# Will this change to a Trainium2 kernel pass its check?

The kernel runs 3 model parts in a row (opt, t5dec, granited) on the 8 cores of one Trainium2 chip. It is written with Tile and Bass and kept as a source tree under src/, which a build step joins into one file. The check builds it, runs it in the instruction-level simulator with the race detector on, and compares the outputs with a reference. The source before the change passes.

## The change

~~~diff
--- a/src/common/pipeline.py
+++ b/src/common/pipeline.py
@@ -1,25 +1,19 @@
 class Pipeline:
     def __init__(self, kit):
         self.kit, self.sections = kit, 0
-        self.full, self.act, self.dve = (kit.tc.alloc_semaphore(f"pipe_{n}") for n in ("full", "act", "dve"))
-    def run(self, groups, outs, out, reads):
-        kit, nc, n = self.kit, self.kit.nc, len(groups)
-        banks = [kit.arena.acc() for _ in range(min(3, n))]
-        empty = lambda g: (self.act, g // 2 + 1) if g % 2 == 0 else (self.dve, g // 2 + 1)
-        done = {(self.full, n): reads, (self.act, (n + 1) // 2): [*banks, out], (self.dve, n // 2): [*banks, out]}
+        self.full, *self.empty = (kit.tc.alloc_semaphore(f"pipe_{n}") for n in ("full", "act", "dve"))
+    def bank(self, terms, view, out, reads):
+        kit, nc, turn = self.kit, self.kit.nc, self.sections % 2
+        acc, empty = kit.arena.acc(), self.empty[turn]
         self.sections += 1
-        with kit.tc.tile_critical(name=f"pipeline{self.sections}", done=done):
-            for g, terms in enumerate(groups):
-                bank = banks[g % len(banks)]
-                if g >= len(banks):
-                    nc.tensor.wait_ge(*empty(g - len(banks)))
-                for a, (l, r) in enumerate(terms):
-                    last = kit.mm(bank[:], l, r, a == 0, a == len(terms) - 1)
-                last.then_inc(self.full, 1)
-                if g % 2 == 0:
-                    nc.scalar.wait_ge(self.full, g + 1)
-                    nc.scalar.copy(out=outs[g], in_=bank[:]).then_inc(self.act, 1)
-                else:
-                    nc.vector.wait_ge(self.full, g + 1)
-                    nc.vector.tensor_copy(out=outs[g], in_=bank[:]).then_inc(self.dve, 1)
+        with kit.tc.tile_critical(name=f"bank{self.sections}", done={(self.full, 1): reads, (empty, 1): [acc, out]}):
+            for a, (l, r) in enumerate(terms):
+                last = kit.mm(acc[:], l, r, a == 0, a == len(terms) - 1)
+            last.then_inc(self.full, 1)
+            if turn:
+                nc.vector.wait_ge(self.full, 1)
+                nc.vector.tensor_copy(out=view, in_=acc[:]).then_inc(empty, 1)
+            else:
+                nc.scalar.wait_ge(self.full, 1)
+                nc.scalar.copy(out=view, in_=acc[:]).then_inc(empty, 1)
 
--- a/src/common/residual.py
+++ b/src/common/residual.py
@@ -8,10 +8,10 @@
     yield kit.rows.free
     k = kit.rows.take()
     y = arena.tile("row", [grp.total, 2048], BF16, k)
-    for n in range(0, 4, 2):
-        cols = [slice(c * 512, (c + 1) * 512) for c in (n, n + 1)]
-        kit.pipeline.run([[(a, b[:, c]) for a, b in zip(m, w)] for c in cols], [y[:, c] for c in cols], y, reads)
-        if n == 0:
+    for n in range(4):
+        cols = slice(n * 512, (n + 1) * 512)
+        kit.pipeline.bank([(a, b[:, cols]) for a, b in zip(m, w)], y[:, cols], y, reads)
+        if n < 3:
             yield Soon(0.0)
     rows = kit.boxes.rows(c)
     kit.exchange.scatter(rows, y[:], ROWS)
--- a/src/common/weave.py
+++ b/src/common/weave.py
@@ -26,8 +26,22 @@
             except StopIteration:
                 self.tasks.remove(task)
                 item = None
+            f = task.gen.gi_frame
+            nm = task.gen.gi_code.co_name + (str(f.f_locals.get("c", getattr(f.f_locals.get("grp", None), "name", ""))) if f else "")
+            self.log = getattr(self, "log", [])
+            self.log.append((self.now, self.kit.pe - before, nm, item if not callable(item) else "cond"))
             self.now += self.kit.pe - before
             task.soon = isinstance(item, Soon)
+            if not self.tasks:
+                prev = None
+                for a, b, n, i in self.log:
+                    if prev and prev[2] == n and b > 0 and a - prev[1] < 0.01: prev[1] = a + b
+                    else:
+                        if prev and prev[1] - prev[0] > 0: print(f"W {prev[0]:7.1f} {prev[1]:7.1f} {prev[2]}")
+                        prev = [a, a + b, n]
+                for a, b, n, i in self.log:
+                    if n in ("chain2", "critical", "taskb"): print(f"V {a:.1f} {b:.2f} {n} {i}")
+                print(f"W end {self.now:.1f} pe {self.kit.pe:.1f}")
             task.cond, task.ready = (item, self.now) if callable(item) else (None, self.now + (item or 0.0))
 class Permits:
     def __init__(self, n):
~~~

## Review

The diff replaces Pipeline.run by Pipeline.bank and calls kit.arena.acc() once per section. Which lines of src/ call the pipeline, the accumulator allocator or tile_critical, and does any caller of run remain outside the diff?

~~~text
$ grep -rnE 'pipeline|Pipeline|acc\(|tile_critical|alloc_semaphore|\.pe\b' src
src/schedule.py:9:from src.common.pipeline import Pipeline
src/schedule.py:30:        kit.weaver, kit.stream, kit.pipeline = Weaver(kit), Stream(kit), Pipeline(kit)
src/common/norm.py:9:    ps = arena.acc()
src/common/kit.py:22:        self.pe = 0.0
src/common/kit.py:27:        self.pe += max(0.03, columns * 0.000513) * (4 if rhs.dtype == F32 else 1)
src/common/kit.py:31:        self.pe += max(0.03, n * 0.000513)
src/common/arena.py:24:    def acc(self):
src/common/stream.py:10:        self.lanes = [kit.tc.alloc_semaphore(f"lane{n}") for n in range(3)]
src/common/stream.py:65:        with self.kit.tc.tile_critical(name=f"load{self.loads}", done={(lane, 16 * len(moves)): [tile]}) as section:
src/common/weave.py:23:            before = self.kit.pe
src/common/weave.py:29:            self.now += self.kit.pe - before
src/common/attend.py:31:    mix = arena.acc()
src/common/pipeline.py:1:class Pipeline:
src/common/pipeline.py:4:        self.full, self.act, self.dve = (kit.tc.alloc_semaphore(f"pipe_{n}") for n in ("full", "act", "dve"))
src/common/pipeline.py:7:        banks = [kit.arena.acc() for _ in range(min(3, n))]
src/common/pipeline.py:11:        with kit.tc.tile_critical(name=f"pipeline{self.sections}", done=done):
src/common/residual.py:13:        kit.pipeline.run([[(a, b[:, c]) for a, b in zip(m, w)] for c in cols], [y[:, c] for c in cols], y, reads)
src/common/residual.py:28:    ps = kit.arena.acc()
src/t5dec/self_attention.py:10:        acc = arena.acc()
src/t5dec/memory.py:20:        acc = arena.acc()
src/t5dec/memory.py:25:        acc = arena.acc()
src/t5dec/ffn.py:10:        acc = arena.acc()
src/t5dec/cross_attention.py:11:    acc = arena.acc()
src/t5dec/cross_attention.py:35:        mixed = arena.acc()[half(h % 2), :P]
src/opt/attention.py:16:        acc = arena.acc()
src/opt/ffn.py:10:        acc = arena.acc()
src/granited/consts.py:40:        ps = kit.arena.acc()
src/granited/attention.py:6:    acc = arena.acc()
src/granited/attention.py:13:    turned = arena.acc()
src/granited/attention.py:51:    acc = arena.acc()
src/granited/attention.py:57:    joined = arena.acc()
src/granited/ffn.py:8:        acc = arena.acc()
src/granited/residual.py:28:    ps = arena.acc()
src/granited/residual.py:37:    acc = kit.arena.acc()
~~~

The grep lists one caller of run, src/common/residual.py:13, which the diff replaces, and src/common/arena.py:24 defines acc. How many PSUM slots stand behind acc, and how do arena tiles get placed?

~~~text
$ cat -n src/common/arena.py | sed -n '1,60p'
1	from concourse import bass
2	from src.common.kit import BF16, F32, P
3	BANK = 2048
4	ACC, SCORE, TURN = (0, 1, 2), (3, 5), (7,)
5	class Arena:
6	    def __init__(self, kit, stack, plan):
7	        tc = kit.tc
8	        self.sbuf = stack.enter_context(tc.tile_pool(name="arena", bufs=1))
9	        self.psum = stack.enter_context(tc.tile_pool(name="banks", bufs=1, space=bass.MemoryType.PSUM))
10	        self.plan, self.count = plan, {}
11	    def next(self, ring, slots):
12	        n = self.count[ring] = self.count.get(ring, -1) + 1
13	        return n % slots
14	    def place(self, name, offset, shape, dtype):
15	        return self.sbuf.tile(list(shape), dtype, name=name, tag=name, offset=offset)
16	    def tile(self, ring, shape, dtype, k=None):
17	        offsets = self.plan[ring]
18	        if k is None:
19	            k = self.next(ring, len(offsets))
20	        return self.place(f"{ring}{k}", offsets[k], shape, dtype)
21	    def banks(self, kind, banks, shape, dtype, k=None):
22	        k = banks[self.next(kind, len(banks)) if k is None else k]
23	        return self.psum.tile(list(shape), dtype, name=f"{kind}{k}", tag=f"{kind}{k}", offset=k * BANK)
24	    def acc(self):
25	        return self.banks("acc", ACC, [P, 512], F32)
26	    def score(self, k):
27	        return self.banks("sc", SCORE, [P, 2, 512], F32, k)
28	    def turn(self):
29	        return self.banks("tp", TURN, [P, 1024], BF16)
~~~

The grep named src/common/residual.py:13 as the caller of run. What does the generator around it hold across its yields, and what are m, w, reads and y?

~~~text
$ cat -n src/common/residual.py | sed -n '1,50p'
1	from src.common.exchange import ROWS
2	from src.common.kit import ALU, BF16, F32, P, by_feature
3	from src.common.weave import Soon
4	SCATTER = 11.0
5	GATHER = 14.0
6	def send_sums(kit, grp, m, w, reads, c=0):
7	    arena = kit.arena
8	    yield kit.rows.free
9	    k = kit.rows.take()
10	    y = arena.tile("row", [grp.total, 2048], BF16, k)
11	    for n in range(0, 4, 2):
12	        cols = [slice(c * 512, (c + 1) * 512) for c in (n, n + 1)]
13	        kit.pipeline.run([[(a, b[:, c]) for a, b in zip(m, w)] for c in cols], [y[:, c] for c in cols], y, reads)
14	        if n == 0:
15	            yield Soon(0.0)
16	    rows = kit.boxes.rows(c)
17	    kit.exchange.scatter(rows, y[:], ROWS)
18	    kit.rows.give(k)
19	    yield Soon(SCATTER)
20	    return rows
21	def share(kit, grp, h, c=0):
22	    full = kit.boxes.full(c)
23	    arrived = kit.exchange.gather(full, h[:])
24	    kit.first_arrived = kit.first_arrived or arrived
25	    yield GATHER
26	    return full
27	def fold(kit, grp, rows, x, new):
28	    ps = kit.arena.acc()
29	    for a, cols in enumerate(by_feature(rows)):
30	        kit.mm(ps[:, a * grp.n : (a + 1) * grp.n], cols, kit.pick[:])
31	    kit.nc.vector.tensor_tensor(out=new[:], in0=ps[:, : grp.width], in1=x[:], op=ALU.add)
32	    return new
33	def own(kit, grp, k):
34	    return kit.arena.tile(f"x_own_{grp.name}", [P, grp.width], F32, k)
35	def add_bias(kit, grp, x, bias, out):
36	    kit.nc.vector.tensor_tensor(out=grp.grid(out[:]), in0=grp.grid(x[:]), in1=grp.over_i(bias), op=ALU.add)
37	    return out
~~~

The grep shows that src/common/weave.py:23 and 29 account for kit.pe, and the diff adds logging there. How does the weaver pick the next task, and can the logging lines fail on a task or a frame?

~~~text
$ cat -n src/common/weave.py | sed -n '1,60p'
1	class Soon(float):
2	    pass
3	class Task:
4	    def __init__(self, gen, rank):
5	        self.gen, self.rank, self.ready, self.cond, self.soon = gen, rank, 0.0, None, False
6	    def runnable(self):
7	        return self.cond is None or self.cond()
8	class Weaver:
9	    def __init__(self, kit):
10	        self.kit, self.now, self.tasks = kit, 0.0, []
11	    def add(self, rank, gen):
12	        task = Task(gen, rank if callable(rank) else lambda: rank)
13	        task.ready = self.now
14	        self.tasks.append(task)
15	    def pick(self):
16	        able = [t for t in self.tasks if t.runnable()]
17	        assert able, f"at {self.now:.0f} us every task waits for another"
18	        self.now = max(self.now, min(t.ready for t in able))
19	        return min((t for t in able if t.ready <= self.now), key=lambda t: (not t.soon, t.rank()))
20	    def run(self):
21	        while self.tasks:
22	            task = self.pick()
23	            before = self.kit.pe
24	            try:
25	                item = next(task.gen)
26	            except StopIteration:
27	                self.tasks.remove(task)
28	                item = None
29	            self.now += self.kit.pe - before
30	            task.soon = isinstance(item, Soon)
31	            task.cond, task.ready = (item, self.now) if callable(item) else (None, self.now + (item or 0.0))
32	class Permits:
33	    def __init__(self, n):
34	        self.open = list(range(n))
35	    def free(self):
36	        return bool(self.open)
37	    def take(self):
38	        return self.open.pop(0)
39	    def give(self, k):
40	        self.open.append(k)
~~~

Reading the three files showed: acc() cycles over PSUM banks 0 to 2 (arena.py:4 and 25), send_sums keeps m and w across yields, and a Soon task sorts first among the ready ones (weave.py:19). Logging needs generator frames; that stays to be checked at the Weaver.add calls. Where does lib define tile_critical and its done counts?

~~~text
$ grep -rnE 'tile_critical|critical|done\b' lib/concourse
(library or docs, not printed)
~~~

The lines of residual.py:6-20 take reads from the caller and yield between sections. Which callers pass m, w and reads, which generators reach the weaver, and which other tasks yield Soon?

~~~text
$ grep -rnE 'send_sums|Soon|\.add\(|weaver|reads' src
src/schedule.py:30:        kit.weaver, kit.stream, kit.pipeline = Weaver(kit), Stream(kit), Pipeline(kit)
src/schedule.py:61:        kit, w = self.kit, self.kit.weaver
src/schedule.py:63:        w.add(LOADS, kit.stream.loader())
src/schedule.py:64:        w.add(CRITICAL, self.critical())
src/schedule.py:65:        w.add(SOURCE, self.prepare())
src/schedule.py:67:            w.add(lambda c=c: CHUNKS + self.opt.stage[c], self.opt.chain(c))
src/schedule.py:68:        w.add(LATE, self.turn_vectors())
src/schedule.py:69:        w.add(LATE, self.outputs())
src/schedule.py:81:        kit.weaver.add(LATE, self.late_constants())
src/schedule.py:90:        self.kit.weaver.add(KEYS, self.granite.keys())
src/schedule.py:99:        kit.weaver.add(KEYS, self.t5_rows())
src/common/norm.py:2:from src.common.weave import Soon
src/common/norm.py:8:    yield Soon(2.5)
src/common/stream.py:45:        yield max(0.0, max(self.due[n] for n in names) - self.kit.weaver.now)
src/common/stream.py:64:        self.clock = max(self.clock, self.kit.weaver.now) + self.pace
src/common/weave.py:1:class Soon(float):
src/common/weave.py:30:            task.soon = isinstance(item, Soon)
src/common/attend.py:3:from src.common.weave import Soon
src/common/attend.py:19:    yield Soon(2.2 + 0.6 * blocks)
src/common/attend.py:30:        yield Soon(2.2 + 0.6 * blocks if not pair else 0.8 + 0.4 * blocks)
src/common/pipeline.py:5:    def run(self, groups, outs, out, reads):
src/common/pipeline.py:9:        done = {(self.full, n): reads, (self.act, (n + 1) // 2): [*banks, out], (self.dve, n // 2): [*banks, out]}
src/common/residual.py:3:from src.common.weave import Soon
src/common/residual.py:6:def send_sums(kit, grp, m, w, reads, c=0):
src/common/residual.py:13:        kit.pipeline.run([[(a, b[:, c]) for a, b in zip(m, w)] for c in cols], [y[:, c] for c in cols], y, reads)
src/common/residual.py:15:            yield Soon(0.0)
src/common/residual.py:19:    yield Soon(SCATTER)
src/t5dec/layer.py:19:        reads = [m, *(t for n in names for t in s.tiles[n])]
src/t5dec/layer.py:20:        rows = yield from residual.send_sums(self.kit, CHUNK, [m[:, a, :] for a in range(len(w))], w, reads)
src/t5dec/cross_attention.py:6:from src.common.weave import Soon
src/t5dec/cross_attention.py:28:    yield Soon(3.5)
src/t5dec/cross_attention.py:34:        yield Soon(1.5)
src/t5dec/cross_attention.py:39:        yield Soon(1.2)
src/build.py:29:            out.add(n.name)
src/build.py:36:                out.add(n.id)
src/build.py:38:                out.add(n.name)
src/build.py:90:            top and self.strong.add(home)
src/build.py:96:                top and self.strong.add(home)
src/build.py:176:        seen.add(a)
src/build.py:182:        begun.add(name)
(45 lines in all)
~~~

The library grep pointed to lib/concourse/tile_rust.pyi, lines 847 to 854, for tile_critical and its done argument. What does that text say of tiles read or written in a section and of the counts in done?

~~~text
$ cat -n lib/concourse/tile_rust.pyi | sed -n '847,915p'
(library or docs, not printed)
~~~

The source grep showed a send_sums call with its reads list at src/t5dec/layer.py:19-20. Which tiles are m and w there, what is released after the call, and in which order?

~~~text
$ cat -n src/t5dec/layer.py | sed -n '1,60p'
1	from src.common import norm, residual
2	from src.common.groups import CHUNK
3	from src.common.kit import BF16, P
4	from src.t5dec import cross_attention, ffn, self_attention
5	from src.t5dec.config import EPS, HT
6	from src.t5dec.memory import Memory
7	class Layer:
8	    def __init__(self, kit, vectors):
9	        self.kit = kit
10	        self.g = {n: vectors["t5" + n][:, 0, :] for n in ("g_a", "g_c", "g_m")}
11	        self.mem = Memory(kit)
12	    def normed(self, gain):
13	        h = self.kit.arena.tile("h_own", [P, CHUNK.width], BF16, 0)
14	        yield from norm.rms_norm(self.kit, CHUNK, self.x[:], self.g[gain], EPS, h[:], 0)
15	        return (yield from residual.share(self.kit, CHUNK, h))
16	    def added(self, m, *names):
17	        s = self.kit.stream
18	        w = [view for n in names for view in s.get(n)]
19	        reads = [m, *(t for n in names for t in s.tiles[n])]
20	        rows = yield from residual.send_sums(self.kit, CHUNK, [m[:, a, :] for a in range(len(w))], w, reads)
21	        residual.fold(self.kit, CHUNK, rows, self.x, self.x)
22	    def task(self, x16, attended):
23	        kit, s = self.kit, self.kit.stream
24	        self.x = residual.own(kit, CHUNK, 1)
25	        kit.nc.vector.tensor_copy(out=self.x[:], in_=x16[:])
26	        h = yield from self.normed("g_a")
27	        names = ["t5w_q", "t5w_k", "t5w_v"]
28	        yield from s.need(*names)
29	        mix = yield from self_attention.mix(kit, h, [s.get(n) for n in names])
30	        s.free(*names)
31	        yield from s.need("t5w_o")
32	        yield from self.added(mix, "t5w_o")
33	        s.free("t5w_o")
34	        h = yield from self.normed("g_c")
35	        yield lambda: self.mem.ready
36	        yield from s.need("t5w_cq")
37	        kit.lulls += 1
38	        mix = yield from cross_attention.mix(kit, h, s.get("t5w_cq"), self.mem)
39	        yield from s.need("t5w_co")
40	        yield from self.added(mix, "t5w_co")
41	        s.free("t5w_cq", "t5w_co")
42	        attended()
43	        h = yield from self.normed("g_m")
44	        kit.lulls += 1
45	        hid = yield from ffn.hidden(kit, h)
46	        downs = [f"t5d{m}" for m in range(0, HT, 2)]
47	        yield from s.need(*downs)
48	        yield from self.added(hid, *downs)
49	        s.free(*downs)
50	        return self.x
~~~

The source grep showed stream.py:65, a second tile_critical with done over lane semaphores and a weight tile. How is a streamed weight slot placed, when may its next load be issued, and does that depend on the pipeline's reads?

~~~text
$ cat -n src/common/stream.py | sed -n '1,72p'
1	from src.common.exchange import AFTER
2	from src.common.kit import BF16, P
3	SLOT = 4096
4	FREELY = 1000
5	class Stream:
6	    def __init__(self, kit):
7	        self.kit = kit
8	        self.offsets = kit.arena.plan["w"]
9	        self.open, self.held, self.views, self.tiles, self.due = list(range(len(self.offsets))), {}, {}, {}, {}
10	        self.lanes = [kit.tc.alloc_semaphore(f"lane{n}") for n in range(3)]
11	        self.loads, self.clock, self.queue = 0, 0.0, []
12	        self.run, self.pace = 512, 3.6
13	        self.budget, self.pending, self.after = FREELY, 0, None
14	        self.stores, self.finished = [], False
15	    def plan(self, name, slots, load):
16	        self.queue.append((name, slots, load))
17	    def slower(self):
18	        self.lanes, self.run, self.pace = self.lanes[:2], 256, 4.8
19	    def window(self, loads, after):
20	        self.budget, self.after = loads, after
21	    def loader(self):
22	        while self.queue:
23	            name, slots, load = self.queue.pop(0)
24	            self.pending = slots
25	            if slots:
26	                yield lambda: len(self.open) >= slots and self.budget >= slots
27	            self.budget, self.pending = self.budget - slots, 0
28	            self.name, self.tiles[name] = name, []
29	            self.views[name] = load()
30	            self.due[name] = self.clock
31	            yield
32	        self.finished = True
33	        for out, box in self.stores:
34	            self.kit.nc.sync.dma_start(out=out, in_=box)
35	    def store(self, out, box):
36	        if self.finished:
37	            self.kit.nc.sync.dma_start(out=out, in_=box)
38	        else:
39	            self.stores.append((out, box))
40	    def need(self, *names):
41	        names_left = [n for n, _, _ in self.queue]
42	        last = max((names_left.index(n) + 1 for n in names if n in names_left), default=0)
43	        self.budget = max(self.budget, sum(slots for _, slots, _ in self.queue[:last]) + self.pending)
44	        yield lambda: all(n in self.views for n in names)
45	        yield max(0.0, max(self.due[n] for n in names) - self.kit.weaver.now)
46	    def get(self, name):
47	        return self.views[name]
48	    def free(self, *names):
49	        for n in names:
50	            self.open += self.held.pop(n)
51	            del self.views[n]
52	    def extend(self, offsets):
53	        self.open += range(len(self.offsets), len(self.offsets) + len(offsets))
54	        self.offsets = self.offsets + offsets
55	    def slot(self):
56	        k = self.open.pop(0)
57	        self.held.setdefault(self.name, []).append(k)
58	        self.tiles[self.name].append(self.kit.arena.place(f"w{k}", self.offsets[k], [P, SLOT], BF16))
59	        return self.tiles[self.name][-1]
60	    def fill(self, tile, moves):
61	        sync = self.kit.nc.sync
62	        lane = self.lanes[self.loads % len(self.lanes)]
63	        self.loads += 1
64	        self.clock = max(self.clock, self.kit.weaver.now) + self.pace
65	        with self.kit.tc.tile_critical(name=f"load{self.loads}", done={(lane, 16 * len(moves)): [tile]}) as section:
66	            for out, src in moves:
67	                sync.dma_start(out=out, in_=src).then_inc(lane, 16)
68	        if self.after is not None:
69	            self.kit.tc.add_manual_dep(section, self.after.ins.name, AFTER, reason="loads wait for the exchange")
70	    def flat(self, src):
71	        n, tile = src.shape[1], self.slot()
72	        ways = max(1, min(4, n // self.run))
~~~

The stub lines read state no rule for done. layer.py:33, 41 and 49 free weights only after added returns, and stream.py:21-31 loads only into open slots, so a load replacing them is traced later. What do the docs say of done in tile_critical?

~~~text
$ grep -rnE 'tile_critical|done=|`done`' docs
(library or docs, not printed)
~~~

weave.py:17 asserts on waiting tasks and schedule.py:67 adds self.opt.chain tasks whose rows may also use the permits that residual.py:9 takes. How does src/opt/chain.py send sums, and does more than one chain share the row permits?

~~~text
$ cat -n src/opt/chain.py | sed -n '1,60p'
1	from collections import Counter
2	from src.common import norm, residual
3	from src.common.consts import const
4	from src.common.groups import CHUNK
5	from src.common.kit import ALU, BF16, F32, P
6	from src.common.weave import Permits
7	from src.opt import attention, ffn, intake, weights
8	from src.opt.config import CHUNKS, EPS, LAYERS, SCALE
9	class Opt:
10	    def __init__(self, kit):
11	        self.kit, self.xs, self.done, self.result = kit, intake.own_tokens(kit), Counter(), {}
12	        self.stage = Counter()
13	        self.hids = Permits(2)
14	    def take_vectors(self, v):
15	        kit, self.v = self.kit, v
16	        b = const(kit, "o_bq8", [P, LAYERS, 2], F32)
17	        kit.nc.vector.tensor_scalar(out=b[:], in0=v["b_q"], scalar1=SCALE, scalar2=None, op0=ALU.mult)
18	        v["b_q"] = b
19	    def passed(self, l, *names):
20	        for n in names:
21	            self.done[l, n] += 1
22	            if self.done[l, n] == CHUNKS:
23	                self.kit.stream.free(f"opt{l}{n}")
24	    def normed(self, c, l, gain, bias):
25	        h = self.kit.arena.tile("h_own", [P, CHUNK.width], BF16, c)
26	        pair = lambda: (self.v[gain][:, l, :], self.v[bias][:, l, :])
27	        yield from norm.layer_norm(self.kit, CHUNK, self.xs[c][:], pair, EPS, h[:], c)
28	        return (yield from residual.share(self.kit, CHUNK, h, c))
29	    def added(self, c, l, step, bias, m, name):
30	        kit, tiles = self.kit, range(m.shape[1])
31	        new = residual.own(kit, CHUNK, 2 * c + step)
32	        residual.add_bias(kit, CHUNK, self.xs[c], self.v[bias][:, l, :], new)
33	        reads = [m, *kit.stream.tiles[name]]
34	        rows = yield from residual.send_sums(kit, CHUNK, [m[:, a, :] for a in tiles], kit.stream.get(name), reads, c)
35	        self.stage[c] += 1
36	        self.xs[c] = residual.fold(kit, CHUNK, rows, new, new)
37	    def chain(self, c):
38	        kit, s, done = self.kit, self.kit.stream, self.done
39	        for l in range(LAYERS):
40	            h = yield from self.normed(c, l, "g_a", "b_a")
41	            yield lambda: l == 0 or done[l - 1, "attended"] == CHUNKS
42	            if c == 0:
43	                self.cache = attention.Cache(kit)
44	            names = [f"opt{l}{n}" for n in "qkv"]
45	            yield from s.need(*names)
46	            bias = {n: self.v[n][:, l, :] for n in ("b_q", "b_k", "b_v")}
47	            q = yield from attention.project(kit, h, c, [s.get(n) for n in names], bias, self.cache)
48	            done[l, "projected"] += 1
49	            self.passed(l, *"qkv")
50	            yield lambda: done[l, "projected"] > c
51	            mix = yield from attention.mix(kit, q, c, self.cache)
52	            done[l, "attended"] += 1
53	            yield from s.need(f"opt{l}o")
54	            yield from self.added(c, l, 1, "b_o", mix, f"opt{l}o")
55	            self.passed(l, "o")
56	            h = yield from self.normed(c, l, "g_m", "b_m")
57	            yield from s.need(f"opt{l}up")
58	            yield self.hids.free
59	            slot = self.hids.take()
60	            hid = yield from ffn.hidden(kit, h, s.get(f"opt{l}up"), self.v["b_up"][:, l, :], slot)
~~~

opt/chain.py:52-55 and t5dec/layer.py:31-33 keep weights held until the sums return; the number of row permits was not shown. The docs grep pointed to programming-models/02-tile.md, lines 118 to 160. What does that page guarantee for shared counts, bank overwrites and writes of disjoint columns under different keys?

~~~text
$ cat -n docs/trainium-docs/programming-models/02-tile.md | sed -n '133,172p'
(library or docs, not printed)
~~~

The page shows that values in done count from section entry, so that sections can share a semaphore. It did not show how disjoint columns are tracked. The remaining question is what the check prints for the changed kernel, with task interleaving still open.

## Verdict

1. The change splits each two-group section of residual.py:11-15 into single-group sections, alternating ACT and DVE by section number, and yields Soon(0.0) after each of the first three, where the old code yielded it once, after the first two groups. weave.py gains logging.
2. Banks: the old run took two banks per section (pipeline.py:7), twice; bank takes one, four times. arena.py:4 and 25 rotate over banks 0 to 2 either way. Formerly the bank was listed under act and dve; now acc is listed under the one semaphore of the engine that copies it, and 02-tile.md:151-153 adds the waits of later users.
3. Counts: full is shared by all sections, but 02-tile.md:147 counts the values in done from each section's entry. Each body adds exactly 1 to full and 1 to empty.
4. Inputs: m and weights are listed at full, 1, after the last matmul on PE. layer.py:33 and chain.py:55 free weights after the sums return. This is closed for weights.
5. y: four sections write disjoint columns; scatter reads y[:] after all four are traced, and y is listed in each. Likely ordered by 02-tile.md:153.
6. The risk that weighs most is open: extra yields may let another Soon task (weave.py:19) run between sections while it holds a bank across its own yield. The cross-attention body was not read. The old code already yielded once there, so harm is unlikely.
7. Logging reads frames, appends to self.log and prints when no task is left; likely harmless.

Forecast: passes.

## The check

~~~text
tile_stack_opt_t5dec_granited.py: 44 modules, 1692 lines
Relative error of output 0 in the simulator: 4.762e-03
Relative error of output 1 in the simulator: 6.260e-03
Relative error of output 2 in the simulator: 7.118e-03
1 passed
~~~

## What the pass rests on

The run passed with three output errors between 4.762e-03 and 7.118e-03, which does not show which order matters most. 02-tile.md says that Tile adds no waits between instructions inside a body. How does the check report the ACT copy of pipeline.py when its wait on full is taken away?

In Pipeline.bank, nc.scalar.wait_ge(self.full, 1) makes the ACT copy start after the last matmul into acc, which alone increments full. Inside a section's body, Tile adds no waits between the instructions. Without this line, nothing in the body orders PE's write of the bank before ACT's read in the sections where turn is 0 (bank1, bank3 and so on). ACT could copy unfinished sums into y, while the waits of later users on the act semaphore would still be met. The race detector should report matmul against copy on one PSUM bank.

~~~diff
--- a/src/common/pipeline.py
+++ b/src/common/pipeline.py
@@ -14,6 +14,5 @@
                 nc.vector.wait_ge(self.full, 1)
                 nc.vector.tensor_copy(out=view, in_=acc[:]).then_inc(empty, 1)
             else:
-                nc.scalar.wait_ge(self.full, 1)
                 nc.scalar.copy(out=view, in_=acc[:]).then_inc(empty, 1)
 
~~~

The build should succeed, and the simulator likely stops with a RaceCondition between a PE matmul and the ACT copy on a PSUM acc bank; a bad-read message on that bank is the second possibility.

~~~text
tile_stack_opt_t5dec_granited.py: 44 modules, 1691 lines
E   concourse.bass_interp.WorkerRaceCondition: Worker process crashed during simulation: 1 (exit code 1), 2 (exit code 1), 3 (exit code 1), 4 (exit code 1), 5 (exit code 1), 6 (exit code 1), 7 (exit code 1), 8 (exit code 1)
E   Worker 1 raised bass_rust.PsumBankConflict: PSUM bank conflict (core 0): Activation READ(acc1_850) and the earlier PE WRITE(acc1_850) both use PSUM bank 1, partitions 0-31, and nothing orders them: the earlier instruction is PE instruction #735 and engine Activation is only synchronized with PE instructions through #725. Two engines may not access one 2048-byte PSUM bank within the same 32-partition quadrant at the same time, reads included and whether or not their bytes overlap (here partitions 0-127 on PE and 0-127 on Activation): the bank is one single-ported RAM per partition and the hardware does not arbitrate. On trn2 the NEFF runs to completion and NRT reports TRAINIUM_NC_ERROR_TYPE_PSUM_COLLISION (NRT_EXEC_COMPLETED_WITH_ERR, code 1004), a colliding read can return corrupted data and a colliding Activation or DVE write is mostly dropped; measured for every pairing of a PE write, an Activation read or write and a DVE read or write in one block, clean across quadrants and across banks. Order the two with a semaphore wait, or put them on different banks. (neuron-cc's schedul
E   Prior Instruction I-854 :  PE Matmult out=[dt.float32@acc1_850_set:[[512, 128], [1, 512]]] in=[dt.bfloat16@w3_196_set+2048:[[4096, 128], [1, 512]], dt.bfloat16@mix0_556_set+128:[[256, 128], [1, 128]]] start_tensor_calc=False stop_tensor_calc=True tile_size=(128, 128) tile_position=(0, 0)  update:S[pipe_full]++1 layer=timed_kernel
E   Current Instruction I-855 : ACT TensorCopy wait:S[Activation_88]>=28 out=[dt.bfloat16@row1_849_set:[[2048, 128], [1, 512]]] in=[dt.float32@acc1_850_set:[[512, 128], [1, 512]]]  update:S[pipe_act]++1 layer=timed_kernel
E   Prior WRITE AP: PhysicalAccessPattern(ap=[[512, 128], [1, 512]], offset=0, dtype=dt.float32, dynamic_ap_info=None, memref='acc1_850', memsetref='acc1_850_set', shape_register=None, bass_ap=None)
E   Current READ AP: PhysicalAccessPattern(ap=[[512, 128], [1, 512]], offset=0, dtype=dt.float32, dynamic_ap_info=None, memref='acc1_850', memsetref='acc1_850_set', shape_register=None, bass_ap=None)
E   Prior Instruction Traceback:
E     File "test_sim_stack_opt_t5dec_granited.py", line 1161, in test_tile_stack_opt_t5dec_granited
E       _rtest()
E     File "test_sim_stack_opt_t5dec_granited.py", line 867, in test_tile_stack_opt_t5dec_granited
E       _ret = tile_stack_opt_t5dec_granited_kernel(tc, ins, outs)
E     File "src/main.py:6, in tile_stack_opt_t5dec_granited_kernel
E       schedule__run(tc, ins, outs)
E     File "src/schedule.py:34, in schedule__run
E       schedule__Program(kit).run()
E     File "src/schedule.py:70, in run
E       w.run()
E     File "src/common/weave.py:25, in run
E       item = next(task.gen)
E     File "src/schedule.py:93, in critical
E       yield from opt.chain(0)
E     File "src/opt/chain.py:54, in chain
E       yield from self.added(c, l, 1, "b_o", mix, f"opt{l}o")
E     File "src/opt/chain.py:34, in added
E       rows = yield from common_residual__send_sums(kit, common_groups__CHUNK, [m[:, a, :] for a in tiles], kit.stream.get(name), reads, c)
E     File "src/common/residual.py:13, in common_residual__send_sums
E       kit.pipeline.bank([(a, b[:, cols]) for a, b in zip(m, w)], y[:, cols], y, reads)
E     File "src/common/pipeline.py:11, in bank
E       last = kit.mm(acc[:], l, r, a == 0, a == len(terms) - 1)
E     File "src/common/kit.py:28, in mm
E       return self.nc.tensor.matmul(out, lhsT=lhsT, rhs=rhs, start=start, stop=stop)
E   Current Instruction Traceback:
E     File "test_sim_stack_opt_t5dec_granited.py", line 1161, in test_tile_stack_opt_t5dec_granited
E       _rtest()
E     File "test_sim_stack_opt_t5dec_granited.py", line 867, in test_tile_stack_opt_t5dec_granited
E       _ret = tile_stack_opt_t5dec_granited_kernel(tc, ins, outs)
E     File "src/main.py:6, in tile_stack_opt_t5dec_granited_kernel
E       schedule__run(tc, ins, outs)
E     File "src/schedule.py:34, in schedule__run
E       schedule__Program(kit).run()
...
E       kit.pipeline.bank([(a, b[:, cols]) for a, b in zip(m, w)], y[:, cols], y, reads)
E     File "src/common/pipeline.py:17, in bank
E       nc.scalar.copy(out=view, in_=acc[:]).then_inc(empty, 1)
E   (The other workers' errors are in this exception's `raised`, and on stderr.)
1 failed
~~~

## Why

In src/common/pipeline.py, the last matmul of each section increments pipe_full, and ACT or DVE waits for that count before it copies the acc bank into its columns of y. With only ACT's wait removed, the run failed with PsumBankConflict: ACT's read of acc1_850 in PSUM bank 1 was not ordered after PE matmul I-854, which writes that bank. That run bears out ACT's wait inside the body. The runs do not isolate DVE's wait, the done entries for acc, y and reads, or the extra yields in send_sums. To carry away: the kernel passed with ACT's copy waiting on pipe_full for the matmuls that fill its bank, and the changed kernel failed with that wait removed.

Read before the verdict: src/common/arena.py:1-60, src/common/residual.py:1-50, src/common/weave.py:1-60, lib/concourse/tile_rust.pyi:847-915, src/t5dec/layer.py:1-60, src/common/stream.py:1-72, src/opt/chain.py:1-60, docs/trainium-docs/programming-models/02-tile.md:133-172.
